# Will this change to a Trainium2 kernel pass its check?

The kernel runs 3 model parts in a row (fnetl, yuan, dsdec) on the 8 cores of one Trainium2 chip. It is written with Tile and Bass and kept as a source tree under src/, which a build step joins into one file. The check builds it, runs it in the instruction-level simulator with the race detector on, and compares the outputs with a reference. The source before the change passes.

## The change

~~~diff
--- a/src/fnetl/fold.py
+++ b/src/fnetl/fold.py
@@ -1,38 +1,31 @@
 import concourse.bass as bass
 from src.common import norms, tables
-from src.common.kinds import ALU, F32, P
+from src.common.kinds import ACT, ALU, F32, P
 from src.common.layout import cols
 from src.common.matmul import chain
-from src.fnetl.config import COLS, D, EPS, HALF, KT, NC, NT
+from src.fnetl.config import COLS, D, EPS, HALF, KT, NT
 def weights(ctx):
-    nc, w, upg, minus, consts = ctx.nc, ctx["f_up"], ctx["f_upg"], ctx["f_minus"], ctx.consts
+    nc, w, upg, consts = ctx.nc, ctx["f_up"], ctx["f_upg"], ctx.consts
     for k in range(KT):
         nc.vector.tensor_scalar(upg[:, k, :], w[:, k // 2, k % 2, :], consts.column("fnetl_g_a0", k), None, ALU.mult)
     nc.vector.tensor_copy(ctx["f_beta"][:].rearrange("p (c m) -> p c m", m=2), consts.tiles("fnetl_b_a0", KT))
-    sums = ctx.bank("colsum", [P, NC], F32)
-    chain(ctx, sums[:], [(consts.ones, upg[:, k, :]) for k in range(KT)])
-    nc.gpsimd.memset(minus[:], 0.0)
-    for row in (0, 32, 64):
-        nc.vector.tensor_scalar(minus[row : row + 1, :], sums[row : row + 1, :], -1.0, None, ALU.mult)
-    rest = minus[64:65, :]
-    nc.vector.scalar_tensor_tensor(rest, sums[64:65, :], -1.0, rest, ALU.mult, ALU.subtract)
-    bias = ctx.bank("bias", [P, NT], F32)
+    ps = ctx.bank("fold", [P, 2, NT], F32)
     for n in range(NT):
-        chain(ctx, bias[:, n : n + 1], [(cols(w[:, k // 2, k % 2, :], n), ctx["f_beta"][:, k : k + 1]) for k in range(KT)])
+        chain(ctx, ps[:, 0, n : n + 1], [(cols(w[:, k // 2, k % 2, :], n), ctx["f_beta"][:, k : k + 1]) for k in range(KT)])
+        chain(ctx, ps[:, 1, n : n + 1], [(cols(upg[:, k, :], n), consts.ones[:, :1]) for k in range(KT)])
     out = ctx["f_bias"][:].rearrange("p (c m) -> p c m", m=2)
-    nc.vector.tensor_tensor(out, bias[:].rearrange("p (c m) -> p c m", m=2), consts.tiles("fnetl_b_m0up", NT), ALU.add)
+    nc.vector.tensor_tensor(out, ps[:, 0].rearrange("p (c m) -> p c m", m=2), consts.tiles("fnetl_b_m0up", NT), ALU.add)
+    nc.vector.tensor_copy(ctx["f_colsum"][:], ps[:, 1])
 def stats(ctx):
-    nc, got, mean, rstd, tmp, mean3 = ctx.nc, ctx["f_sumsg"], ctx["f_mean"], ctx["f_rstd"], ctx["f_tmp"], ctx["f_mean3"]
+    nc, got, rstd, shift, tmp = ctx.nc, ctx["f_sumsg"], ctx["f_rstd"], ctx["f_shift"], ctx["f_tmp"]
     for par in (1, 0):
         first, second = (ctx.bank(n, [P, COLS], F32, "side") for n in ("s1", "s2"))
         for i, ps in enumerate((first, second)):
             nc.tensor.matmul(ps[:], lhsT=ctx["f_eight"][:], rhs=got[:, par, i, :], start=True, stop=True)
-        nc.vector.tensor_scalar(mean[:, par], first[:], 1.0 / D, None, ALU.mult)
-        nc.vector.tensor_tensor(tmp[:, par], mean[:, par], mean[:, par], ALU.mult)
+        nc.scalar.activation(tmp[:, par], first[:], ACT.Square, scale=1.0 / D)
         nc.vector.scalar_tensor_tensor(tmp[:, par], second[:], 1.0 / D, tmp[:, par], ALU.mult, ALU.subtract)
         norms.rsqrt(ctx, rstd[:, par], tmp[:, par], EPS)
-        nc.vector.tensor_copy(mean3[:, par, :], mean[:96, par])
-        nc.vector.tensor_tensor(mean3[32:64, par, :], mean[32:64, par], mean3[32:64, par, :], ALU.subtract)
+        nc.vector.scalar_tensor_tensor(shift[:, par], first[:], -1.0 / D, rstd[:, par], ALU.mult, ALU.mult)
     tables.use(ctx, tables.GELU)
 def residual(ctx):
     nc, consts = ctx.nc, ctx.consts
@@ -41,8 +34,8 @@
         own = bass.ds(ctx.me * HALF, HALF)
         def over(t):
             return t[:, par, own][:, None, :].to_broadcast([P, KT, HALF])
-        nc.vector.tensor_tensor(c[:], ctx[f"f_xg{par}"][:, :, own], over(ctx["f_mean"]), ALU.subtract)
-        nc.vector.tensor_tensor(c[:], c[:], over(ctx["f_rstd"]), ALU.mult)
+        nc.vector.tensor_tensor(c[:], ctx[f"f_xg{par}"][:, :, own], over(ctx["f_rstd"]), ALU.mult)
+        nc.vector.tensor_tensor(c[:], c[:], over(ctx["f_shift"]), ALU.add)
         nc.vector.tensor_tensor(four(c), four(c), consts.wide("fnetl_g_a0", KT, c), ALU.mult)
         nc.vector.tensor_tensor(four(c), four(c), consts.wide("fnetl_b_a0", KT, c), ALU.add)
         nc.vector.tensor_tensor(four(out), four(c), consts.wide("fnetl_b_m0down", KT, c), ALU.add)
--- a/src/fnetl/mix_time.py
+++ b/src/fnetl/mix_time.py
@@ -19,24 +19,28 @@
                 ctx.nc.tensor.transpose(ps[64 * i : 64 * i + 64, at : at + n], half, ident[:n, :n])
     evac.copy(ctx.nc, ctx[f"f_{name}T"][:, t, :], ps[:], "vector" if t % 2 else "scalar")
 def run(ctx):
-    nc, a, x = ctx.nc, ctx["f_a"], ctx["f_xT"]
-    for name in ("cos", "sin"):
+    a, cuts = ctx["f_a"], {par: slice(COLS * (1 - par), COLS * (1 - par) + COLS) for par in (1, 0)}
+    banks = {par: ctx.bank("y", [P, COLS], F32, "side") for par in (1, 0)}
+    for i, name in enumerate(("cos", "sin")):
         for t in range(TT):
             turn(ctx, name, t)
+        for par in (1, 0):
+            pairs = [(a[:, t, i, :], ctx[f"f_{name}T"][:, t, cuts[par]]) for t in range(TT)]
+            chain(ctx, banks[par][:], pairs, start=i == 0, stop=i == 1)
+            if i:
+                finish(ctx, par, banks[par])
     for par in (1, 0):
-        ps, v = ctx.bank("y", [P, COLS], F32), ctx[f"f_v{par}"]
-        cut = slice(COLS * (1 - par), COLS * (1 - par) + COLS)
-        chain(ctx, ps[:], [(a[:, t, i, :], ctx[f"f_{n}T"][:, t, cut]) for i, n in enumerate(("cos", "sin")) for t in range(TT)])
-        own = x[:, bass.ds(ctx.me, 1)].rearrange("p o t n -> p (o t) n")
-        nc.vector.tensor_tensor(
-            v[:, :256].rearrange("p (t n) -> p t n", t=2), ps[:, :256].rearrange("p (t n) -> p t n", t=2), own[:, par:4:2, :], ALU.add
-        )
-        nc.vector.tensor_tensor(v[:, 256:], ps[:, 256:], own[:, 4, 64 * par : 64 * par + 64], ALU.add)
-        ctx.exchange.gather(f"f_xg{par}", v[:])
-        nc.vector.tensor_tensor(ctx[f"f_vq{par}"][:], v[:], v[:], ALU.mult)
-        for i, src in enumerate((v, ctx[f"f_vq{par}"])):
+        for i, src in enumerate((ctx[f"f_v{par}"], ctx[f"f_vq{par}"])):
             row = ctx.bank("sums", [1, COLS], F32)
-            nc.tensor.matmul(row[:], lhsT=ctx.consts.ones[:, :1], rhs=src[:], start=True, stop=True)
-            nc.scalar.copy(ctx["f_sums"][:, par, i, :], row[:])
+            ctx.nc.tensor.matmul(row[:], lhsT=ctx.consts.ones[:, :1], rhs=src[:], start=True, stop=True)
+            ctx.nc.scalar.copy(ctx["f_sums"][:, par, i, :], row[:])
     ctx.exchange.meet("f_sumsg", ctx["f_sums"][:])
+def finish(ctx, par, ps):
+    nc, v = ctx.nc, ctx[f"f_v{par}"]
+    own = ctx["f_xT"][:, bass.ds(ctx.me, 1)].rearrange("p o t n -> p (o t) n")
+    two = "p (t n) -> p t n"
+    nc.vector.tensor_tensor(v[:, :256].rearrange(two, t=2), ps[:, :256].rearrange(two, t=2), own[:, par:4:2, :], ALU.add)
+    nc.vector.tensor_tensor(v[:, 256:], ps[:, 256:], own[:, 4, 64 * par : 64 * par + 64], ALU.add)
+    ctx.exchange.gather(f"f_xg{par}", v[:])
+    nc.vector.tensor_tensor(ctx[f"f_vq{par}"][:], v[:], v[:], ALU.mult)
 
--- a/src/fnetl/mlp.py
+++ b/src/fnetl/mlp.py
@@ -8,7 +8,7 @@
     banks = []
     for n in range(NT):
         ps = ctx.bank("up", [P, COLS], F32)
-        chain(ctx, ps[:], [(cols(ctx["f_upg"][:, k, :], n), xg[:, k, :]) for k in range(KT)], stop=False)
+        chain(ctx, ps[:], [(cols(ctx["f_upg"][:, k, :], n), xg[:, k, :]) for k in range(KT)])
         banks.append(ps)
         if not stats:
             finish(ctx, par, n, ps, pre, hid)
@@ -18,9 +18,10 @@
             finish(ctx, par, n, ps, pre, hid)
 def finish(ctx, par, n, ps, pre, hid):
     nc = ctx.nc
-    nc.tensor.matmul(ps[:], lhsT=cols(ctx["f_minus"], n), rhs=ctx["f_mean3"][:, par, :], start=False, stop=True)
-    nc.vector.tensor_tensor(pre[:, n % 2, :], ps[:], ctx["f_rstd"][:, par], ALU.mult)
-    nc.scalar.activation(hid[:, n, :], pre[:, n % 2, :], ACT.Gelu_apprx_tanh, bias=ctx["f_bias"][:, n : n + 1])
+    out = pre[:, n % 2, :]
+    nc.vector.tensor_tensor(out, ps[:], ctx["f_rstd"][:, par], ALU.mult)
+    nc.vector.scalar_tensor_tensor(out, ctx["f_shift"][:, par], ctx["f_colsum"][:, n : n + 1], out, ALU.mult, ALU.add)
+    nc.scalar.activation(hid[:, n, :], out, ACT.Gelu_apprx_tanh, bias=ctx["f_bias"][:, n : n + 1])
 def down(ctx, par):
     nc, w, hid, part = ctx.nc, ctx["f_down"], ctx[f"f_hid{par}"], ctx[f"f_part{par}"]
     for m in range(KT):
--- a/src/fnetl/plan.py
+++ b/src/fnetl/plan.py
@@ -7,16 +7,15 @@
     for name in ("cos", "sin"):
         plan.tile(f"f_{name}T", [P, TT, T], "f_time", "f_time")
     plan.tile("f_upg", [P, KT, NC], "f_fold", "f_up0")
-    plan.tile("f_minus", [96, NC], "f_fold", "f_up0")
+    plan.tile("f_colsum", [P, NT], "f_fold", "f_up0", F32)
     plan.tile("f_bias", [P, NT], "f_fold", "f_up0", F32)
     plan.tile("f_beta", [P, KT], "f_fold", "f_fold")
     plan.tile("f_sums", [1, 2, 2, COLS], "f_time", "f_up1", F32)
     plan.tile("f_sumsg", [8, 2, 2, COLS], "start", "f_up1", F32)
     plan.tile("f_eight", [8, P], "start", "f_up1", F32)
-    plan.tile("f_mean", [P, 2, COLS], "f_up1", "f_up0", F32)
+    plan.tile("f_shift", [P, 2, COLS], "f_up1", "f_up0", F32)
     plan.tile("f_rstd", [P, 2, COLS], "f_up1", "f_up0", F32)
     plan.tile("f_tmp", [P, 2, COLS], "f_up1", "f_up1", F32)
-    plan.tile("f_mean3", [96, 2, COLS], "f_up1", "f_up0")
     plan.tile("f_y0g", [P, 8, KT, HALF], "late", "f_out0")
     plan.tile("f_y0c", [P, KT, 8 * HALF], "f_out0", "f_out0")
     plan.tile("f_rows1", [P, 3, 1024], "f_out1", "y_normed")
--- a/src/schedule.py
+++ b/src/schedule.py
@@ -44,7 +44,6 @@
     ("f_time", mix_time.run, CRITICAL),
     ("f_fold", fold.weights, FILLER),
     ("d_tables", d_prepare.tables, FILLER),
-    ("warm0", lambda ctx: warm(ctx, 12), FILLER),
     ("f_up1", lambda ctx: mlp.up(ctx, 1, fold.stats), CRITICAL),
     ("f_down1", lambda ctx: mlp.down(ctx, 1), CRITICAL),
     ("f_rest", fold.residual, FILLER),
@@ -54,7 +53,6 @@
     ("f_norm_b1", lambda ctx: norm_b.run(ctx, 1), CRITICAL),
     ("f_hand", hand_on, CRITICAL),
     ("f_down0", lambda ctx: mlp.down(ctx, 0), FILLER),
-    ("warm1", lambda ctx: warm(ctx, 12), FILLER),
     ("late", lambda ctx: ctx.exchange.open("late", LATE), CRITICAL),
     ("y_squares", qkv.squares, CRITICAL),
     ("y_fuse_v", lambda ctx: prepare.fuse(ctx, "y_wv", 1, 512), FILLER),
@@ -66,7 +64,6 @@
     ("y_project", project.run, CRITICAL),
     ("f_send0", f_output.send, FILLER),
     ("f_out1", f_output.odd, FILLER),
-    ("warm2", lambda ctx: warm(ctx, 8), FILLER),
     ("y_normed", ffn.normed, CRITICAL),
     ("y_glu", ffn.glu, CRITICAL),
     ("d_uk", d_prepare.turn_uk, FILLER),
@@ -84,16 +81,13 @@
     ("d_send", value.send, CRITICAL),
     ("y_reduce", ffn.reduce, FILLER),
     ("y_rows", y_output.rows, FILLER),
-    ("warm3", lambda ctx: warm(ctx, 6), FILLER),
     ("d_value", value.run, CRITICAL),
     ("d_project", value.project, CRITICAL),
     ("f_out0", f_output.even, FILLER),
-    ("warm4", lambda ctx: warm(ctx, 8), FILLER),
     ("d_x4", value.sum_parts, CRITICAL),
     ("y_out", y_output.send, FILLER),
     ("d_glu", d_ffn.glu, CRITICAL),
     ("d_down", d_ffn.down, CRITICAL),
-    ("warm5", lambda ctx: warm(ctx, 20), FILLER),
     ("d_out", d_ffn.out, CRITICAL),
 )
 def loads(ins):
~~~

## Review

The change rewrites the fnetl fold, mix_time, mlp and plan files and drops six warm steps from src/schedule.py. Which files make up src, so that the bank allocator, the planner and the exchange can be located?

~~~text
$ wc -l src/*
    1 src/NAME
  206 src/build.py
   64 src/common/arena.py
   36 src/common/consts.py
   30 src/common/context.py
   11 src/common/evac.py
   37 src/common/exchange.py
   12 src/common/kinds.py
   22 src/common/layout.py
    6 src/common/matmul.py
   21 src/common/norms.py
    5 src/common/order.py
   11 src/common/softmax.py
   37 src/common/stream.py
    7 src/common/tables.py
   12 src/common/transposes.py
   71 src/dsdec/attend.py
   29 src/dsdec/config.py
   37 src/dsdec/ffn.py
   25 src/dsdec/loads.py
   28 src/dsdec/newtoken.py
   50 src/dsdec/plan.py
   44 src/dsdec/prepare.py
   43 src/dsdec/query.py
   33 src/dsdec/value.py
   18 src/fnetl/config.py
   50 src/fnetl/fold.py
   21 src/fnetl/loads.py
   31 src/fnetl/mix_depth.py
   41 src/fnetl/mix_time.py
   30 src/fnetl/mlp.py
   26 src/fnetl/norm_b.py
   17 src/fnetl/output.py
   38 src/fnetl/plan.py
   19 src/main.py
  114 src/schedule.py
   42 src/yuan/attend.py
   16 src/yuan/config.py
   58 src/yuan/ffn.py
   24 src/yuan/loads.py
    6 src/yuan/output.py
   37 src/yuan/plan.py
   29 src/yuan/prepare.py
   15 src/yuan/project.py
   45 src/yuan/qkv.py
 1555 total
~~~

The listing named the common files arena.py, context.py, exchange.py and matmul.py beside the fnetl and schedule files. How does src/common/arena.py place SBUF tiles over the steps, and what does it refuse?

~~~text
$ cat -n src/common/arena.py | sed -n '1,64p'
1	import math
2	from src.common.kinds import BANK, BF16, width
3	CONSTS = 2_560
4	TOP = 212_736
5	BANKS = {"main": (0, 1, 2, 3, 4, 5), "side": (6, 7)}
6	def size(shape, dtype):
7	    return -(-math.prod(shape[1:]) * width(dtype) // 32) * 32
8	class Plan:
9	    def __init__(self, stages):
10	        self.index = {name: i for i, name in enumerate(stages)}
11	        self.items, self.at = {}, {}
12	    def tile(self, name, shape, first, last, dtype=BF16):
13	        assert name not in self.items, name
14	        life = self.index[first], self.index[last]
15	        assert life[0] <= life[1], (name, first, last)
16	        self.items[name] = (tuple(shape), dtype, life)
17	    def pack(self):
18	        short = []
19	        for power in (1.0, 0.5, 0.25, 2.0, 0.0, 0.75, 1.5, 3.0):
20	            short.append(self._first_fit(power))
21	            if short[-1] <= 0:
22	                return
23	        raise AssertionError(f"the plan is {min(short)} bytes too large")
24	    def _first_fit(self, power):
25	        def key(item):
26	            shape, dtype, (a, b) = item[1]
27	            return -size(shape, dtype) * (b - a + 2) ** power
28	        placed, over = [], 0
29	        for name, (shape, dtype, (a, b)) in sorted(self.items.items(), key=key):
30	            n, at = size(shape, dtype), CONSTS
31	            rivals = sorted((lo, hi) for lo, hi, x, y in placed if x <= b and a <= y)
32	            for lo, hi in rivals:
33	                if at + n <= lo:
34	                    break
35	                at = max(at, hi)
36	            over = max(over, at + n - TOP)
37	            placed.append((at, at + n, a, b))
38	            self.at[name] = at
39	        return over
40	class Arena:
41	    def __init__(self, sbuf, psum):
42	        self.sbuf, self.psum = sbuf, psum
43	        self.turns = {"main": 0, "side": 0}
44	        self.count = 0
45	    def _name(self, name):
46	        self.count += 1
47	        return f"{name}_{self.count}"
48	    def place(self, name, shape, dtype, at):
49	        assert at % 32 == 0 and 0 <= at and at + size(shape, dtype) <= TOP, (name, at)
50	        return self.sbuf.tile(list(shape), dtype, name=self._name(name), offset=at)
51	    def bank(self, name, shape, dtype, ring):
52	        assert math.prod(shape[1:]) * width(dtype) <= BANK, (name, shape)
53	        turn, banks = self.turns[ring], BANKS[ring]
54	        self.turns[ring] = turn + 1
55	        at = banks[turn % len(banks)]
56	        return self.psum.tile(list(shape), dtype, name=self._name(name), offset=at * BANK)
57	class Span:
58	    def __init__(self, start, end=TOP):
59	        self.at, self.end = start, end
60	    def take(self, shape, dtype):
61	        at = self.at
62	        self.at += size(shape, dtype)
63	        assert self.at <= self.end, (at, shape, self.end)
64	        return at
~~~

The listing named src/common/context.py with 30 lines, the likely home of ctx.bank. How are PSUM banks chosen for the default and the side kind?

~~~text
$ cat -n src/common/context.py | sed -n '1,30p'
1	from dataclasses import dataclass, field
2	from typing import Any
3	@dataclass
4	class Ctx:
5	    tc: Any
6	    nc: Any
7	    ins: dict
8	    outs: list
9	    arena: Any
10	    plan: Any
11	    stream: Any = None
12	    exchange: Any = None
13	    consts: Any = None
14	    me: Any = None
15	    stage: str = ""
16	    table: str = ""
17	    filler: bool = False
18	    banks: list = ()
19	    new_rows: Any = None
20	    marks: dict = field(default_factory=dict)
21	    kept: dict = field(default_factory=dict)
22	    def bank(self, name, shape, dtype, ring=None):
23	        return self.arena.bank(name, shape, dtype, ring or ("side" if self.filler else "main"))
24	    def mark(self, inst):
25	        self.marks.setdefault(self.stage, inst.ins)
26	    def __getitem__(self, name):
27	        if name not in self.kept:
28	            shape, dtype, _ = self.plan.items[name]
29	            self.kept[name] = self.arena.place(name, shape, dtype, self.plan.at[name])
30	        return self.kept[name]
~~~

The listing named src/schedule.py with 114 lines, from which the change drops six warm entries. What is the step order, and where is warm defined?

~~~text
$ cat -n src/schedule.py | sed -n '1,80p'
1	from src.common import tables
2	from src.common.arena import Plan
3	from src.common.consts import Consts
4	from src.common.order import warm
5	from src.common.stream import plan_loads
6	from src.dsdec import attend as d_attend
7	from src.dsdec import config as dsdec
8	from src.dsdec import ffn as d_ffn
9	from src.dsdec import loads as d_loads
10	from src.dsdec import query, value
11	from src.dsdec import plan as d_plan
12	from src.dsdec import prepare as d_prepare
13	from src.fnetl import config as fnetl
14	from src.fnetl import loads as f_loads
15	from src.fnetl import fold, mix_depth, mix_time, mlp, norm_b
16	from src.fnetl import output as f_output
17	from src.fnetl import plan as f_plan
18	from src.yuan import attend, ffn, prepare, project, qkv
19	from src.yuan import config as yuan
20	from src.yuan import loads as y_loads
21	from src.yuan import output as y_output
22	from src.yuan import plan as y_plan
23	VECTORS = fnetl.VECTORS + yuan.VECTORS + dsdec.VECTORS
24	SPLIT = {**fnetl.SPLIT, **yuan.SPLIT, **dsdec.SPLIT}
25	def start(ctx):
26	    ctx.me = ctx.nc.vector.partition_id()
27	    tables.use(ctx, tables.EXP)
28	    ctx.exchange.open("early", EARLY)
29	    ctx.consts = Consts(ctx, VECTORS)
30	    ctx.nc.gpsimd.memset(ctx["f_eight"][:], 1.0)
31	def hand_on(ctx):
32	    ctx.exchange.gather("y_x1", ctx["f_y0T1"][:])
33	EARLY = ("f_xg1", "f_xg0", "f_sumsg", "f_recv1", "f_recv0", "y_x1")
34	LATE = ("y_mixg0", "y_mixg1", "y_x2g0", "y_x2g1", "f_y0g")
35	LAST = ("y_lasts0", "y_lasts1", "d_paid", "y_recv0", "y_recv1", "d_ctxs", "d_x4s", "d_parts")
36	OUTPUT = (("y1_met", [40, 2048]),)
37	PIECES = [(b, c) for b in range(dsdec.OWN) for c in range(dsdec.CT + 1)]
38	CRITICAL, FILLER = range(2)
39	STAGES = (
40	    ("start", start, CRITICAL),
41	    ("warm", lambda ctx: warm(ctx, 12), FILLER),
42	    ("f_depth", mix_depth.run, CRITICAL),
43	    ("consts", lambda ctx: ctx.consts.turn(ctx), FILLER),
44	    ("f_time", mix_time.run, CRITICAL),
45	    ("f_fold", fold.weights, FILLER),
46	    ("d_tables", d_prepare.tables, FILLER),
47	    ("warm0", lambda ctx: warm(ctx, 12), FILLER),
48	    ("f_up1", lambda ctx: mlp.up(ctx, 1, fold.stats), CRITICAL),
49	    ("f_down1", lambda ctx: mlp.down(ctx, 1), CRITICAL),
50	    ("f_rest", fold.residual, FILLER),
51	    ("f_up0", lambda ctx: mlp.up(ctx, 0), FILLER),
52	    ("y_fuse", lambda ctx: prepare.fuse(ctx, "y_wqk", 2, 0), FILLER),
53	    ("y_tables", prepare.tables, FILLER),
54	    ("f_norm_b1", lambda ctx: norm_b.run(ctx, 1), CRITICAL),
55	    ("f_hand", hand_on, CRITICAL),
56	    ("f_down0", lambda ctx: mlp.down(ctx, 0), FILLER),
57	    ("warm1", lambda ctx: warm(ctx, 12), FILLER),
58	    ("late", lambda ctx: ctx.exchange.open("late", LATE), CRITICAL),
59	    ("y_squares", qkv.squares, CRITICAL),
60	    ("y_fuse_v", lambda ctx: prepare.fuse(ctx, "y_wv", 1, 512), FILLER),
61	    ("y_qk", qkv.qk, CRITICAL),
62	    ("y_rope1", qkv.rope_tables, CRITICAL),
63	    ("y_rope2", qkv.rope, CRITICAL),
64	    ("y_attend", attend.run, CRITICAL),
65	    ("f_norm_b0", lambda ctx: norm_b.run(ctx, 0), FILLER),
66	    ("y_project", project.run, CRITICAL),
67	    ("f_send0", f_output.send, FILLER),
68	    ("f_out1", f_output.odd, FILLER),
69	    ("warm2", lambda ctx: warm(ctx, 8), FILLER),
70	    ("y_normed", ffn.normed, CRITICAL),
71	    ("y_glu", ffn.glu, CRITICAL),
72	    ("d_uk", d_prepare.turn_uk, FILLER),
73	    ("last", lambda ctx: ctx.exchange.open("last", LAST, OUTPUT), CRITICAL),
74	    ("y_down", ffn.down, CRITICAL),
75	    ("d_cache0", lambda ctx: d_prepare.turn_cache(ctx, *PIECES[:6]), FILLER),
76	    ("d_sum", query.sum_last, CRITICAL),
77	    ("d_norm", query.norm, CRITICAL),
78	    ("d_cache1", lambda ctx: d_prepare.turn_cache(ctx, *PIECES[6:8]), FILLER),
79	    ("d_query", query.run, CRITICAL),
80	    ("y_scatter", ffn.scatter, FILLER),
~~~

The listing named src/common/matmul.py with 6 lines; the change calls chain with start and stop values across two chains. What signature does chain have, and how does it set start and stop?

~~~text
$ cat -n src/common/matmul.py | sed -n '1,6p'
1	def chain(ctx, out, pairs, start=True, stop=True):
2	    pairs = list(pairs)
3	    for i, (lhsT, rhs) in enumerate(pairs):
4	        inst = ctx.nc.tensor.matmul(out, lhsT=lhsT, rhs=rhs, start=start and i == 0, stop=stop and i == len(pairs) - 1)
5	        if i == 0:
6	            ctx.mark(inst)
~~~

The listing named src/fnetl/mix_time.py with 41 lines. What stands before the changed run in this file, and which tiles and banks does turn use between the two halves of the accumulation?

~~~text
$ cat -n src/fnetl/mix_time.py | sed -n '1,41p'
1	import concourse.bass as bass
2	from src.common import evac
3	from src.common.kinds import ALU, BF16, F32, P
4	from src.common.layout import cols
5	from src.common.matmul import chain
6	from src.fnetl.config import COLS, T, TT
7	BLOCKS = [(c, m, 128 if c < 2 else 64) for m in (1, 0) for c in range(3)]
8	def turn(ctx, name, t):
9	    table, ident = ctx[f"f_{name}"], ctx.consts.ident
10	    ps = ctx.bank("tT", [P, T], BF16)
11	    for c, m, n in BLOCKS:
12	        at = COLS * (1 - m) + 128 * c
13	        rows = table[:n, c, m, :]
14	        if t < TT - 1:
15	            ctx.nc.tensor.transpose(ps[:, at : at + n], cols(rows, t), ident[:n, :n])
16	        else:
17	            for i in range(2):
18	                half = rows[:, 512 + i :: 2]
19	                ctx.nc.tensor.transpose(ps[64 * i : 64 * i + 64, at : at + n], half, ident[:n, :n])
20	    evac.copy(ctx.nc, ctx[f"f_{name}T"][:, t, :], ps[:], "vector" if t % 2 else "scalar")
21	def run(ctx):
22	    nc, a, x = ctx.nc, ctx["f_a"], ctx["f_xT"]
23	    for name in ("cos", "sin"):
24	        for t in range(TT):
25	            turn(ctx, name, t)
26	    for par in (1, 0):
27	        ps, v = ctx.bank("y", [P, COLS], F32), ctx[f"f_v{par}"]
28	        cut = slice(COLS * (1 - par), COLS * (1 - par) + COLS)
29	        chain(ctx, ps[:], [(a[:, t, i, :], ctx[f"f_{n}T"][:, t, cut]) for i, n in enumerate(("cos", "sin")) for t in range(TT)])
30	        own = x[:, bass.ds(ctx.me, 1)].rearrange("p o t n -> p (o t) n")
31	        nc.vector.tensor_tensor(
32	            v[:, :256].rearrange("p (t n) -> p t n", t=2), ps[:, :256].rearrange("p (t n) -> p t n", t=2), own[:, par:4:2, :], ALU.add
33	        )
34	        nc.vector.tensor_tensor(v[:, 256:], ps[:, 256:], own[:, 4, 64 * par : 64 * par + 64], ALU.add)
35	        ctx.exchange.gather(f"f_xg{par}", v[:])
36	        nc.vector.tensor_tensor(ctx[f"f_vq{par}"][:], v[:], v[:], ALU.mult)
37	        for i, src in enumerate((v, ctx[f"f_vq{par}"])):
38	            row = ctx.bank("sums", [1, COLS], F32)
39	            nc.tensor.matmul(row[:], lhsT=ctx.consts.ones[:, :1], rhs=src[:], start=True, stop=True)
40	            nc.scalar.copy(ctx["f_sums"][:, par, i, :], row[:])
41	    ctx.exchange.meet("f_sumsg", ctx["f_sums"][:])
~~~

The arena lines showed that side has two banks, 6 and 7. Open hazards: y banks on side, accumulation left open across turn, dropped warm stages as waits or indices, repacked SBUF, shift and colsum order, fold bank. The listing named src/main.py with 19 lines. How does src/main.py order stages and fillers?

~~~text
$ cat -n src/main.py | sed -n '1,19p'
1	import concourse.bass as bass
2	from concourse import mybir
3	from src import schedule
4	from src.common.arena import Arena
5	from src.common.context import Ctx
6	from src.common.exchange import Exchange
7	from src.common.stream import Stream
8	HAND_SET = {mybir.EngineType.PE, mybir.EngineType.Activation, mybir.EngineType.DVE, mybir.EngineType.SP}
9	def input_shard_spec():
10	    return dict(schedule.SPLIT)
11	def tile_stack_fnetl_yuan_dsdec_kernel(tc, ins, outs):
12	    with (
13	        tc.tile_pool(name="arena", bufs=1) as sbuf,
14	        tc.tile_pool(name="banks", bufs=1, space=bass.MemoryType.PSUM) as psum,
15	        tc.manual_schedule(engines=HAND_SET),
16	    ):
17	        ctx = Ctx(tc, tc.nc, ins, outs, Arena(sbuf, psum), schedule.plan(ins))
18	        ctx.stream, ctx.exchange = Stream(ctx, schedule.loads(ins)), Exchange(ctx)
19	        schedule.run(ctx)
~~~

The plan lines of fnetl name lifetimes by stage. Does any line of src still name one of the dropped warm stages, or f_minus, f_mean, f_mean3?

~~~text
$ grep -rnE 'warm|f_minus|f_mean|marks|\.mark\(|"side"|f_time|f_fold' src
src/schedule.py:4:from src.common.order import warm
src/schedule.py:41:    ("warm", lambda ctx: warm(ctx, 12), FILLER),
src/schedule.py:44:    ("f_time", mix_time.run, CRITICAL),
src/schedule.py:45:    ("f_fold", fold.weights, FILLER),
src/schedule.py:47:    ("warm0", lambda ctx: warm(ctx, 12), FILLER),
src/schedule.py:57:    ("warm1", lambda ctx: warm(ctx, 12), FILLER),
src/schedule.py:69:    ("warm2", lambda ctx: warm(ctx, 8), FILLER),
src/schedule.py:87:    ("warm3", lambda ctx: warm(ctx, 6), FILLER),
src/schedule.py:91:    ("warm4", lambda ctx: warm(ctx, 8), FILLER),
src/schedule.py:96:    ("warm5", lambda ctx: warm(ctx, 20), FILLER),
src/common/arena.py:5:BANKS = {"main": (0, 1, 2, 3, 4, 5), "side": (6, 7)}
src/common/arena.py:43:        self.turns = {"main": 0, "side": 0}
src/common/stream.py:23:        mark = self.ctx.marks.get(stage)
src/common/order.py:2:def warm(ctx, n):
src/common/order.py:3:    ps = ctx.bank("warm", [P, 512], F32, "side")
src/common/matmul.py:6:            ctx.mark(inst)
src/common/context.py:20:    marks: dict = field(default_factory=dict)
src/common/context.py:23:        return self.arena.bank(name, shape, dtype, ring or ("side" if self.filler else "main"))
src/common/context.py:25:        self.marks.setdefault(self.stage, inst.ins)
src/fnetl/mlp.py:21:    nc.tensor.matmul(ps[:], lhsT=cols(ctx["f_minus"], n), rhs=ctx["f_mean3"][:, par, :], start=False, stop=True)
src/fnetl/plan.py:4:    plan.tile("f_xT", [P, KT, TT, P], "f_depth", "f_time")
src/fnetl/plan.py:6:    plan.tile("f_a", [P, TT, 2, P], "f_depth", "f_time")
src/fnetl/plan.py:8:        plan.tile(f"f_{name}T", [P, TT, T], "f_time", "f_time")
src/fnetl/plan.py:9:    plan.tile("f_upg", [P, KT, NC], "f_fold", "f_up0")
src/fnetl/plan.py:10:    plan.tile("f_minus", [96, NC], "f_fold", "f_up0")
src/fnetl/plan.py:11:    plan.tile("f_bias", [P, NT], "f_fold", "f_up0", F32)
src/fnetl/plan.py:12:    plan.tile("f_beta", [P, KT], "f_fold", "f_fold")
src/fnetl/plan.py:13:    plan.tile("f_sums", [1, 2, 2, COLS], "f_time", "f_up1", F32)
src/fnetl/plan.py:16:    plan.tile("f_mean", [P, 2, COLS], "f_up1", "f_up0", F32)
src/fnetl/plan.py:19:    plan.tile("f_mean3", [96, 2, COLS], "f_up1", "f_up0")
src/fnetl/plan.py:26:        plan.tile(f"f_v{par}", [P, COLS], "f_time", up)
src/fnetl/plan.py:27:        plan.tile(f"f_vq{par}", [P, COLS], "f_time", "f_time")
src/fnetl/fold.py:8:    nc, w, upg, minus, consts = ctx.nc, ctx["f_up"], ctx["f_upg"], ctx["f_minus"], ctx.consts
src/fnetl/fold.py:25:    nc, got, mean, rstd, tmp, mean3 = ctx.nc, ctx["f_sumsg"], ctx["f_mean"], ctx["f_rstd"], ctx["f_tmp"], ctx["f_mean3"]
src/fnetl/fold.py:27:        first, second = (ctx.bank(n, [P, COLS], F32, "side") for n in ("s1", "s2"))
src/fnetl/fold.py:44:        nc.vector.tensor_tensor(c[:], ctx[f"f_xg{par}"][:, :, own], over(ctx["f_mean"]), ALU.subtract)
src/fnetl/loads.py:12:        return Load(f"f_{name}", (128, 3, 2, T), lambda t: [(t[:, :2], rows(src[:512, :])), (t[:64, 2], end)], "start", "f_time")
src/dsdec/newtoken.py:5:    ps = ctx.bank("new", [OWN, LAT + ROT], BF16, "side")
src/dsdec/newtoken.py:23:    ps = ctx.bank("newT", [P, CT + 1, OWN + 1], BF16, "side")
src/dsdec/attend.py:26:            ctx.mark(inst)
(42 lines in all)
~~~

The grep showed no line outside the change naming f_minus, f_mean or a dropped warm. What do the pages say on hand-set order and tiles over one another at fixed offsets?

~~~text
$ grep -rnE 'done=|done \{|manual_schedule|offset=|released|cumulative|semaphore race' docs
(library or docs, not printed)
~~~

The docs grep is to answer for offsets; the other open point is the activation function that stats newly uses. Where in src/common does ACT.Square or another tables.use stand, and what are the lines of src/common/tables.py?

~~~text
$ grep -rnE 'ACT\.Square|tables\.(use|EXP|GELU)|^(EXP|GELU|SILU|def use)|load_act|ctx\.table|isa_tables|table' src/common
src/common/tables.py:1:EXP = "natural_log_exp_and_others"
src/common/tables.py:2:GELU = "gelu_apprx_tanh_and_others"
src/common/tables.py:3:SILU = "silu_and_others"
src/common/tables.py:4:def use(ctx, name):
src/common/tables.py:5:    if ctx.table != name:
src/common/tables.py:6:        ctx.nc.scalar.preload_act_table_set(name)
src/common/tables.py:7:        ctx.table = name
src/common/consts.py:18:        self.table = ctx.arena.place("vec", [P, 2, total], F32, span.take([P, 2, total], F32))
src/common/consts.py:26:            ctx.nc.vector.tensor_copy(self.table[:, m, :], ps[:])
src/common/consts.py:30:        return self.table[:, m, r : r + 1]
src/common/consts.py:36:        return self.table[:, :, r0 : r0 + count // 2].rearrange("p m c -> p c m")
src/common/context.py:16:    table: str = ""
src/common/softmax.py:1:from src.common import tables
src/common/softmax.py:5:    tables.use(ctx, tables.EXP)
src/common/norms.py:2:from src.common import tables
src/common/norms.py:6:    tables.use(ctx, tables.EXP)
~~~

Square is absent from src/common, and the EXP and GELU tables are chosen by src/common/tables.py lines 1 to 7. The docs grep pointed to 02-tile.md lines 48 to 65 for offsets. Which use of overlapping tiles is refused, and what does a first write wait for?

~~~text
$ cat -n docs/trainium-docs/programming-models/02-tile.md | sed -n '46,68p'
(library or docs, not printed)
~~~

The remaining open point is whether Square is in the exp table set, and how start and stop treat a bank that holds finished columns. What do the docs say of Square in table sets and of accumulation flags?

~~~text
$ grep -rnE '[Ss]quare.*(table|set)|(table|set).*[Ss]quare|start=True.*(bank|clear|zero|region|pending)|(bank|zero region|pending).*start=' docs
(library or docs, not printed)
~~~

The docs grep pointed to 02-psum.md lines 13, 14, 105 and 169: a start clears flags and not data, and the simulator's group check, where a matmul does not skip it, lets one group be open per bank and 32-partition quadrant. It did not show whether Square is in the exp table set; that stays open, as does the new SBUF packing. Does the changed kernel pass the check?

## Verdict

1. The change splits the y sums around the sin transposes on side banks, replaces f_minus and f_mean3 with f_colsum and f_shift, and drops six warm stages.
2. Banks: arena.py line 5 gives side banks 6 and 7. The two y tiles take one each; turn and sums take main, since f_time is CRITICAL (context.py line 23), so no side tile comes between. Each bank holds one open group, which the PSUM page allows. In fold the columns are closed one after another, and a start clears flags, not data.
3. Values: xg*rstd + shift, with shift = -mean*rstd, equals the old form. colsum*shift is added in F32, so the split of the mean is not needed.
4. Lifetimes: f_shift covers f_up1, f_rest and f_up0; f_colsum covers f_fold to f_up0. The grep for warm found its stage entries, import and definition, and no lifetime.
5. Order: main.py lines 8 and 15 fix PE, Activation, DVE and SP in program order; Tile adds the data waits, also over shared offsets. Sends keep their order f_xg1, f_xg0, f_sumsg.
6. Open, and weighing most: the packing after the stage indices moved, though tiles shrink (likely fits), and Square in the table set (likely there).

Forecast: passes.

## The check

~~~text
tile_stack_fnetl_yuan_dsdec.py: 43 modules, 1384 lines
Relative error of output 0 in the simulator: 4.028e-03
Relative error of output 1 in the simulator: 7.251e-03
Relative error of output 2 in the simulator: 8.254e-03
1 passed
~~~

## What the pass rests on

The run passed, with outputs matching to at most 8.254e-03, so the packing and Square did not stop it. A new element is that two y sums stay open in side banks while the sin transposes run. Does the kernel still build if the y tiles come from the main ring that turn also uses?

The "side" argument keeps the open y sums away from the transposes. On main, y takes ring places 0 and 1, the five cos tiles places 2 to 6 (six banks, so place 6 is the bank of the first y tile, before its first write), and the first sin tile place 7, the bank of the second y tile, which already holds its cos half. Its transpose must wait for the last use of that y tile, whose sin chain stands later on the hand-ordered PE. Tile should refuse this cycle at the build.

~~~diff
--- a/src/fnetl/mix_time.py
+++ b/src/fnetl/mix_time.py
@@ -20,7 +20,7 @@
     evac.copy(ctx.nc, ctx[f"f_{name}T"][:, t, :], ps[:], "vector" if t % 2 else "scalar")
 def run(ctx):
     a, cuts = ctx["f_a"], {par: slice(COLS * (1 - par), COLS * (1 - par) + COLS) for par in (1, 0)}
-    banks = {par: ctx.bank("y", [P, COLS], F32, "side") for par in (1, 0)}
+    banks = {par: ctx.bank("y", [P, COLS], F32) for par in (1, 0)}
     for i, name in enumerate(("cos", "sin")):
         for t in range(TT):
             turn(ctx, name, t)
~~~

A deadlock at the build is likely: Tile's scheduler should report the first sin transpose tile, tT, waiting for the slot of the second y tile, whose last matmuls stand behind it on PE.

~~~text
tile_stack_fnetl_yuan_dsdec.py: 43 modules, 1384 lines
E   concourse.bass_interp.DeadlockException: Deadlock detected!
E   Tile y_wqk_87_646 (needed by I-2893, InstRemoteWaitInc from src/common/stream.py:30) is waiting for a slot of tag 'offset=33280 bytes=16384 bufs=1 align_bytes=32' of pool 'arena' (bufs=1); live tiles on the bytes of that tag's free slots: f_sin_17_163.
E   Tile tT_45_375 (needed by I-376, InstMatmult from src/fnetl/mix_time.py:15) is waiting for a slot of tag 'offset=10240 bytes=2048 bufs=1 align_bytes=32' of pool 'banks' (bufs=1); all of that tag's slots are held by y_38_317.
E   If the tiles on a line above must be live at the same time, raise bufs= for their tag or give some of them another tag.
E   If tiles on the same bytes must be live at the same time, give one of them other bytes, for example with offset= or a larger ring window.
Core 0 deadlocked waiting for tile slot y_wqk_87_646 (space=SB, bytes=2097152, tag=Some("offset=33280 bytes=16384 bufs=1 align_bytes=32_arena_95")) in I-2893
Core 0 deadlocked waiting for tile slot tT_45_375 (space=PSUM, bytes=262144, tag=Some("offset=10240 bytes=2048 bufs=1 align_bytes=32_banks_98")) in I-376
(cores stuck: [0]; every core's waits and its program are in check.log)
1 failed
~~~

## Why

In src/fnetl/mix_time.py the changed run opens both y sums with the cos chains and closes them after the sin transposes. Both y tiles come from the side ring, banks 6 and 7 in src/common/arena.py, while turn takes its tT tiles from main, banks 0 to 5. With only the y tiles moved to main, the build stopped: tT_45, needed by a matmul instruction from line 15, waited for offset 10240, held by y_38, whose sin chain stands after that transpose on PE. That run bears out the ring choice; the runs do not isolate the f_shift and f_colsum arithmetic, the dropped warm stages or the SBUF packing. In these runs, the build held where no tT tile on a y sum's bank stood between that sum's first and last matmul in PE order, and failed where one did.

Read before the verdict: src/common/arena.py:1-64, src/common/context.py:1-30, src/schedule.py:1-80, src/common/matmul.py:1-6, src/fnetl/mix_time.py:1-41, src/main.py:1-19, docs/trainium-docs/programming-models/02-tile.md:46-68.
